# Will this change to a Trainium2 kernel pass its check?

The kernel runs 3 model parts in a row (internlm, longf, tinymoe) on the 8 cores of one Trainium2 chip. It is written with Tile and Bass and kept as a source tree under src/, which a build step joins into one file. The check builds it, runs it in the instruction-level simulator with the race detector on, and compares the outputs with a reference. The source before the change passes.

## The change

~~~diff
--- a/src/common/program.py
+++ b/src/common/program.py
@@ -11,12 +11,11 @@
         self.marks = Marks(tc)
         self.stream = Stream(tc, self.marks)
         self.flips = Banks(self.arena, [0, 1])
-        self.spread = Banks(self.arena, [2, 3, 4, 5])
         self.pairs = Banks(self.arena, [2, 3])
         self.wide = Banks(self.arena, [2, 3, 4, 5], width=2)
         self.turns = Banks(self.arena, [5, 4])
         self.mixes = Banks(self.arena, [5])
-        self.heads = Banks(self.arena, [6, 7])
+        self.heads = Banks(self.arena, [7, 6])
         self.parts = Banks(self.arena, [4, 5])
         self.far = Banks(self.arena, [6, 7])
         self.near = Banks(self.arena, [2, 3])
--- a/src/internlm/attention.py
+++ b/src/internlm/attention.py
@@ -5,7 +5,7 @@
 from src.internlm.config import HEAD, QUERIES, SCALE, TILES
 BANK_TILES = 4
 def score(k, plan, i, g):
-    ring = k.pairs if i < BANK_TILES else k.wide
+    ring = (k.pairs if i else k.parts) if i < BANK_TILES else k.wide
     out = ring.take("score", [P, i + 1, P], F32)
     query, keys = plan.qkT[:, i, g, :], plan.qkT[:, :, QUERIES, :]
     for first in range(0, i + 1, BANK_TILES):
@@ -13,21 +13,23 @@
         k.nc.tensor.matmul(out[:, first:last, :], lhsT=query, rhs=keys[:, first:last, :], start=True, stop=last <= i)
     chain(k.nc, out[:, i, :], [(k.consts.ident[:], k.consts.upto[:])], start=False)
     return out
+def score_heads(k, plan, i):
+    plan.scores[i] = [score(k, plan, i, g)[:].rearrange("t j r -> t (j r)") for g in range(QUERIES)]
 def begin_weights(k, plan, i):
-    scores = [score(k, plan, i, g)[:].rearrange("t j r -> t (j r)") for g in range(QUERIES)]
     tiles = plan.weighted[i] = [plan.weights.take() for _ in range(QUERIES)]
     flat = [t[:].rearrange("t j r -> t (j r)")[:, : (i + 1) * P] for t in tiles]
     plan.scored[i] = flat, plan.small.take()[:]
-    exponents(k.nc, flat, scores, SCALE, plan.scored[i][1])
+    exponents(k.nc, flat, plan.scores[i], SCALE, plan.scored[i][1])
 def end_weights(k, plan, i):
     normalize(k.nc, *plan.scored[i])
 def weigh(k, plan, i):
+    score_heads(k, plan, i)
     begin_weights(k, plan, i)
     end_weights(k, plan, i)
-def flip_weights(k, plan, i):
+def flip_weights(k, plan, i, engines=("dve", "act")):
     count = i + 1
     turned = plan.weightsT.take()
-    for g, engine in enumerate(("dve", "act")):
+    for g, engine in enumerate(engines):
         bank = k.turns.take("turn", [P, count, P], BF16)
         flip(k.nc, bank, [plan.weighted[i][g][:, j, :] for j in range(count)], k.consts.ident)
         copy(k.nc, engine, turned[:, :count, g, :], bank[:])
--- a/src/internlm/loads.py
+++ b/src/internlm/loads.py
@@ -13,7 +13,7 @@
         yield Load(tile, tile[:], k.ins[f"internlm_{name}"][rows, :].rearrange("(i p) e -> p i e", p=P))
 def first_loads(k, plan):
     x = [Load(plan.x[i], plan.x[i][:], k.ins["internlm_x"][i * P : (i + 1) * P, :]) for i in range(TILES)]
-    yield Load(plan.gain_row, plan.gain_row[:], k.ins["internlm_g_a"][:].unsqueeze(0), "scalar")
+    yield Load(plan.gain_raw, plan.gain_raw[:], k.ins["internlm_g_a"][:].rearrange("(p s) -> p s", s=STEPS), "scalar")
     yield x[0]
     yield from projection_loads(k, plan, 0, (1, 2))
     yield x[1]
--- a/src/internlm/output.py
+++ b/src/internlm/output.py
@@ -11,9 +11,9 @@
     bank = banks.take("share", [P, columns.stop - columns.start], F32)
     chain(k.nc, bank[:], [(plan.mixed[i][:, g, :], plan.w_o[:, g, columns]) for g in range(QUERIES)])
     return bank[:]
-def near_part(k, link, plan, i):
+def near_part(k, link, plan, i, engines=("act", "dve")):
     part = plan.near_part.take()
-    for columns, engine in zip(HALVES, ("act", "dve")):
+    for columns, engine in zip(HALVES, engines):
         copy(k.nc, engine, part[:, columns], share(k, k.parts, plan, i, columns))
     rows.scatter(link, plan.near_parts[i][:], part[:])
 def near_sum(k, link, plan, i):
@@ -33,7 +33,7 @@
     part = part[:] if i == 0 else part[:, :, FAR]
     for width, first, count, mine in ((FAR_COLUMNS, READ, BANK_OWNERS, FAR), (NEAR_COLUMNS, 0, CORES // 2, FIRST))[: 2 if i == 0 else 1]:
         for owners, columns in by_owners(first, width, count):
-            bank = share(k, k.parts, plan, i, columns)
+            bank = share(k, k.parts if i == 1 else k.far, plan, i, columns)
             copy(k.nc, engines[n % len(engines)], part[:, owners, mine], bank.rearrange("t (s c) -> t s c", c=width))
             n += 1
     link.scatter(plan.far_parts[i][:], part, "R t S c -> S t R c")
--- a/src/internlm/plan.py
+++ b/src/internlm/plan.py
@@ -1,4 +1,4 @@
-from src.common.arena import A, B, C, D, Ring
+from src.common.arena import A, C, D, Ring
 from src.common.memory import GATHERED, WORK, WORK_END, X_OWN, Y_ALL
 from src.common.types import BF16, CORES, F32, P
 from src.internlm.config import (
@@ -41,16 +41,15 @@
         self.y_far = s.take("y_far", [P, PACK], BF16, "crit2-moe")
         self.far = k.nc.dram_tensor("far", [CORES, P, PACK], BF16)
         self.first_xT = a.sbuf("first_xT", [P, STEPS, P], BF16, A + 8192, "attn1-attn2")
-        self.near_part = Ring(a, "near_part", [P, READ], BF16, B + 33_792, 2, "attn1-attn2")
-        self.far_part = Ring(a, "far_part", [P, CORES, BOTH], BF16, B + 25_600, 2, "proj1-attn2")
+        self.near_part = s.ring("near_part", [P, READ], BF16, 2, "attn1-attn2")
+        self.far_part = Ring(a, "far_part", [P, CORES, BOTH], BF16, A + 28_672, 2, "proj1-attn2")
         self.junk = Ring(a, "junk", [P, WIDTH], BF16, A + 24_576, 1, "load-attn1")
-        self.xg = Ring(a, "xg", [P, WIDTH], BF16, A + 28_672, 2, "load-attn1")
-        self.gain = a.sbuf("gain", [P, WIDTH], BF16, B + 25_600, "load-attn1")
-        self.gain_row = a.sbuf("gain_row", [1, WIDTH], BF16, B + 29_696, "load")
         s = k.area(WORK, WORK_END)
         self.angles = [
             [s.take(name, [P, len(part), HEAD // 2], BF16, "load-attn1") for name in ("cos", "sin")] for part in ANGLE_PARTS
         ]
+        self.gain_raw = s.take("gain_raw", [P, STEPS], BF16, "load")
+        self.gain = s.take("gain", [P, STEPS], F32, "load-attn1")
         self.root = s.take("root", [P, TILES], F32, "load-attn1")
         self.mean_square = s.take("mean_square", [P, TILES], F32, "load-attn1")
         self.raw = s.ring("raw", [P, TURNED, HEAD], BF16, 1, "attn1")
@@ -62,8 +61,8 @@
         self.weightsT = s.ring("weightsT", [P, TILES, QUERIES, P], BF16, 1, "attn1")
         self.small = s.ring("small", [P, 4, QUERIES], F32, 4, "attn1")
         self.mix = k.area(X_OWN, Y_ALL).ring("mix", [P, QUERIES, P], BF16, TILES, "attn1-attn2")
-        self.scaled, self.flipped, self.projected, self.raws, self.heads = {}, {}, {}, {}, {}
-        self.scored, self.weighted, self.mixed = {}, {}, {}
+        self.flipped, self.projected, self.raws, self.heads = {}, {}, {}, {}
+        self.scores, self.scored, self.weighted, self.mixed = {}, {}, {}, {}
     def angles_of(self, i):
         part = next(n for n, tiles in enumerate(ANGLE_PARTS) if i in tiles)
         return [t[:, i - ANGLE_PARTS[part][0], :] for t in self.angles[part]]
--- a/src/internlm/tokens.py
+++ b/src/internlm/tokens.py
@@ -2,18 +2,18 @@
 from src.common.evac import copy
 from src.common.norms import inverse_root, mean_square
 from src.common.pe import flip
-from src.common.types import ALU, BF16, F32, P
-from src.internlm.config import EPS, FAR_COLUMNS, NEAR_COLUMNS, READ, STEPS, WIDTH, spot
+from src.common.types import BF16, P
+from src.internlm.config import CHUNKS, EPS, FAR_COLUMNS, NEAR_COLUMNS, READ, STEPS, WIDTH, spot
 HALF = STEPS // 2
-def spread_gain(k, plan):
-    size = WIDTH // 4
-    for n in range(4):
-        columns, bank = slice(n * size, (n + 1) * size), k.spread.take("gain", [P, size], F32)
-        k.nc.tensor.matmul(bank[:], lhsT=k.consts.row(0, 1, P), rhs=plan.gain_row[:, columns], start=True, stop=True)
-        copy(k.nc, ("dve", "act")[n % 2], plan.gain[:, columns], bank[:])
-def scale_tokens(k, plan, i):
-    plan.scaled[i] = plan.xg.take()
-    k.nc.vector.tensor_tensor(plan.scaled[i][:], plan.x[i][:], plan.gain[:], ALU.mult)
+def widen_gain(k, plan):
+    k.nc.vector.tensor_copy(plan.gain[:], plan.gain_raw[:])
+def scale_weights(k, plan, chunk, weights):
+    size = STEPS // CHUNKS
+    for n in range(size):
+        gain = plan.gain[:, chunk * size + n : chunk * size + n + 1]
+        for w in weights:
+            rows = plan.w[chunk][w][:, n, :]
+            k.nc.vector.tensor_scalar_mul(rows, rows, gain)
 def statistics(k, plan, i, core):
     one = slice(i, i + 1)
     mean_square(k.nc, plan.mean_square[:, one], plan.x[i][:], WIDTH, plan.junk.take()[:])
@@ -24,7 +24,7 @@
         k.nc.gpsimd.tensor_copy(mine[:, FAR_COLUMNS:], plan.x[i][:, bass.ds(core * NEAR_COLUMNS, NEAR_COLUMNS)])
 def flip_tokens(k, plan, i):
     xT = plan.flipped[i] = plan.xT.take() if i else plan.first_xT
-    blocks = plan.scaled[i][:].rearrange("t (p s) -> t s p", s=STEPS)
+    blocks = plan.x[i][:].rearrange("t (p s) -> t s p", s=STEPS)
     for half, engine in enumerate(("dve", "act")):
         bank = k.flips.take("flip", [P, HALF, P], BF16)
         flip(k.nc, bank, [blocks[:, half * HALF + s, :] for s in range(HALF)], k.consts.ident)
--- a/src/longf/near.py
+++ b/src/longf/near.py
@@ -34,11 +34,12 @@
     row_stats(k.nc, scratch[:, 12:14], halves, scratch[:, 0:12])
     standardize(k.nc, [out[:, half] for half in HALVES], halves, scratch[:, 12:14], EPS, scratch[:, 14:17], k.consts.half[:count, :])
 def norm_mid(k, plan):
-    norm_rows(k, plan, plan.near_wide[:], plan.near_out)
+    plan.near_mid = plan.near_wide.take()
+    norm_rows(k, plan, plan.near_mid[:], plan.near_out)
 def flip_mid(k, plan):
     for h, engine in enumerate(("act", "dve")):
         bank = k.flips.take("flip", [P, STEPS // 2, NEAR], BF16)
-        flip(k.nc, bank, cut(plan.near_wide[:, HALVES[h]]), k.consts.ident)
+        flip(k.nc, bank, cut(plan.near_mid[:, HALVES[h]]), k.consts.ident)
         for n in range(STEPS // 2):
             s = h * STEPS // 2 + n
             gain, bias = norm_of(plan, "a", s)
@@ -59,10 +60,11 @@
         chain(k.nc, out[h][:, n * P : (n + 1) * P], [(plan.near_midT[:, s, :], k.consts.eighth[:])], start=False, stop=False)
 def lower(k, link, plan):
     pairs = [(plan.near_hidden[:, f, :], plan.w_down[:, f, :]) for f in range(HIDDEN_STEPS)]
+    part = plan.near_wide.take()
     for h, engine in enumerate(("act", "dve")):
         wide_chain(k, plan.near_down, pairs, False, True, [h])
-        copy(k.nc, engine, plan.near_part[:, HALVES[h]], plan.near_down[h][:])
-    rows.scatter(link, plan.near_parts[:], plan.near_part[:])
+        copy(k.nc, engine, part[:, HALVES[h]], plan.near_down[h][:])
+    rows.scatter(link, plan.near_parts[:], part[:])
 def sum_parts(k, link, plan):
     out = half_tiles(k, "near_sum", NEAR_OWN)
     wide_chain(k, out, [(plan.near_owners[:], plan.near_parts[:])], True, True)
--- a/src/longf/plan.py
+++ b/src/longf/plan.py
@@ -27,19 +27,19 @@
         s = k.area(WORK, WORK_END - 1760)
         self.mix = s.take("mix2", [P, TOKENS], BF16, "attn2-ffn2")
         self.mix_all = s.take("mix2_all", [P, CORES, OWN], BF16, "attn2-ffn2")
-        self.near_wide = s.take("near_wide", [NEAR, WIDTH], BF16, "crit2")
         self.scored, self.weighted, self.flipped = {}, {}, {}
     def _near(self, k):
         a = k.arena
         s = k.area(LATE, LATE + 4096)
         self.xT = s.ring("x2T", [P, STEPS, P], BF16, 2, "attn2-crit2")
+        self.last_xT = a.sbuf("last_x2T", [P, STEPS, P], BF16, WORK_END - 3296, "crit2")
         self.near_mix = s.take("near_mix", [P, NEAR], BF16, "attn2-crit2")
         self.near_owners = s.take("near_owners", [NEAR, NEAR_OWN], BF16, "attn2-crit2")
         self.picks = [s.take("pick", [P, NEAR], BF16, "attn2-crit2") for _ in range(2)]
         s = k.area(LATE + 4096, LATE + 8192)
         self.near_hidden = s.take("near_hidden", [P, HIDDEN_STEPS, NEAR], BF16, "crit2")
         self.near_midT = s.take("near_midT", [P, STEPS, NEAR], BF16, "crit2")
-        self.near_part = s.take("near_part", [NEAR, WIDTH], BF16, "crit2")
+        self.near_wide = s.ring("near_wide", [NEAR, WIDTH], BF16, 1, "crit2")
         s = k.area(D + 3520, D + 8192)
         self.near_mix_all = s.take("near_mix_all", [P, CORES, NEAR], BF16, "load-crit2")
         self.near_parts = s.take("near_parts", [NEAR, WIDTH], BF16, "load-crit2")
@@ -60,8 +60,9 @@
         self.y = s.take("y2", [P, HALF], BF16, "ffn2-out")
         s = k.area(WEIGHTS2 + 4608, WEIGHTS2 + 13_824)
         self.part = [s.take("part2", [P, CORES, STEPS // 2, OWN], BF16, "moe") for _ in range(2)]
-        s = k.area(GATHERED + 12_288, GATHERED + 20_480)
+        s = k.area(GATHERED, GATHERED + 6144)
         self.midT_all = s.take("mid2T_all", [P, CORES, STEPS, OWN], BF16, "ffn2")
+        s = k.area(D + 34_816, D + 36_864)
         self.x_own = s.take("x2_own", [P, HALF], BF16, "ffn2")
         self.eighth = s.take("b_down_eighth", [P, STEPS], F32, "ffn2")
         s = k.area(D + 28_672, D + 36_864)
--- a/src/longf/tokens.py
+++ b/src/longf/tokens.py
@@ -5,7 +5,7 @@
 def rows_of(before, j):
     return before.y_near[FIRST_TILE + j][:]
 def flip_tokens(k, plan, before, j):
-    plan.flipped[j] = plan.xT.take()
+    plan.flipped[j] = plan.xT.take() if j < TILES - 1 else plan.last_xT
     bank = k.flips.take("flip", [P, STEPS, P], BF16)
     flip(k.nc, bank, cut(rows_of(before, j)), k.consts.ident)
     copy(k.nc, "act" if j == TILES - 1 else "dve", plan.flipped[j][:], bank[:])
--- a/src/schedule.py
+++ b/src/schedule.py
@@ -60,8 +60,8 @@
             "load_w_o": lambda: self.load(loads1.output_loads(k, p, self.core)),
             "stats": lambda i: tokens1.statistics(k, p, i, self.pool_core),
             "flip": lambda i: tokens1.flip_tokens(k, p, i),
-            "spread_gain": lambda: tokens1.spread_gain(k, p),
-            "scale": lambda i: tokens1.scale_tokens(k, p, i),
+            "widen_gains": lambda: tokens1.widen_gain(k, p),
+            "scale": lambda c, *weights: tokens1.scale_weights(k, p, c, weights),
             "kv": kv,
             "q": q,
             "raise_heads": lambda i: qkv1.scale_heads(k, p, i),
@@ -76,9 +76,10 @@
             "weigh": lambda i: attention1.weigh(k, p, i),
             "begin_weights": lambda i: attention1.begin_weights(k, p, i),
             "end_weights": lambda i: attention1.end_weights(k, p, i),
-            "flip_weights": lambda i: attention1.flip_weights(k, p, i),
+            "flip_weights": lambda i, *engines: attention1.flip_weights(k, p, i, engines or ("dve", "act")),
+            "score": lambda i: attention1.score_heads(k, p, i),
             "mix": lambda i: attention1.mix_values(k, p, i),
-            "near_part": lambda i: output1.near_part(k, self.link, p, i),
+            "near_part": lambda i, *engines: output1.near_part(k, self.link, p, i, engines or ("act", "dve")),
             "near_sum": lambda i: output1.near_sum(k, self.link, p, i),
             "far_part": lambda i, *engines: output1.far_part(k, self.link, p, i, engines or ("act", "dve")),
             "far_sum": lambda i: output1.far_sum(k, p, i),
@@ -88,9 +89,10 @@
         }
     def longf(self):
         k, p = self.k, self.two
+        def own_links():
+            self.connect([t[:] for t in (p.mix_all, p.midT_all, *p.parts)], 4, "own")
         def last_links():
-            arrivals = (p.mix_all, p.midT_all, *p.parts, self.three.parts, self.three.y_all)
-            self.connect([*(t[:] for t in arrivals), self.one.far[:, :, :]], 8, "last")
+            self.connect([p.midT_all[:], self.three.parts[:], self.three.y_all[:], self.one.far[:, :, :]], 4, "last")
         group = attention2.near_group()
         tile = attention2.tile_group
         near_steps = (
@@ -132,7 +134,7 @@
             "flip2": lambda j: tokens2.flip_tokens(k, p, self.one, j),
             "project2": lambda j: qkv2.project(k, p, j),
             "flip_heads2": lambda j: qkv2.flip_heads(k, p, j),
-            "links": last_links,
+            "links": lambda n: (own_links, last_links)[n](),
             "load_heads": lambda: self.load(loads2.head_loads(k, p, self.pool_core)),
             "load_biases": lambda: self.load(loads2.bias_loads(k, p, self.core)),
             "load_rows": lambda: self.load(loads2.row_loads(k, p)),
--- a/src/score.py
+++ b/src/score.py
@@ -7,7 +7,8 @@
     return lambda *numbers, after=None: Step(name, numbers, after)
 stats = step("stats")
 flip = step("flip")
-spread_gain = step("spread_gain")
+widen_gains = step("widen_gains")
+score = step("score")
 scale = step("scale")
 load_w_o = step("load_w_o")
 kv = step("kv")
@@ -71,35 +72,34 @@
 load_lift = step("load_lift")
 load_lower = step("load_lower")
 INTERNLM = (
-    spread_gain(), wake(20), scale(0), flip(0), stats(0), load_w_o(), load_biases(), load_rows(), load_lift(0, 0),
-    kv(0, 0), scale(1), flip(1), stats(1), kv(0, 1), raise_key(), turn_key(), scale(2), load_heads(),
-    kv(1, 0), kv(1, 1), flip_key(), flip(2), stats(2), q(1, 0), q(1, 1), scale(3), raise_heads(1), turn(1), kv(2, 0),
-    flip(3), stats(3), kv(2, 1), flip_heads(1), q(2, 0), begin_weights(1), q(2, 1), raise_heads(2), end_weights(1), turn(2),
-    kv(3, 0), late_consts(), kv(3, 1), flip_weights(1), q(3, 0), flip_heads(2), mix(1), q(3, 1), raise_heads(3), begin_weights(2), turn(3),
-    near_part(1), q(0, 0), flip_heads(3), end_weights(2), begin_weights(3), flip_weights(2), mix(2), q(0, 1), end_weights(3),
-    flip_weights(3), near_part(2), mix(3), wake(5), near_part(3), raise_query(), turn_query(),
+    wake(36), widen_gains(), flip(0), stats(0), scale(0, 1, 2), load_w_o(), load_biases(), load_rows(), load_lift(0, 0),
+    kv(0, 0), flip(1), stats(1), scale(1, 1, 2), kv(0, 1), raise_key(), turn_key(), load_heads(),
+    kv(1, 0), kv(1, 1), flip_key(), flip(2), stats(2), scale(0, 0), q(1, 0), scale(1, 0), q(1, 1), raise_heads(1), turn(1), kv(2, 0),
+    flip(3), stats(3), kv(2, 1), flip_heads(1), q(2, 0), score(1), begin_weights(1), q(2, 1), raise_heads(2), end_weights(1), turn(2),
+    kv(3, 0), late_consts(), near_consts(), kv(3, 1), flip_weights(1), q(3, 0), flip_heads(2), mix(1), q(3, 1), raise_heads(3),
+    score(2), begin_weights(2), turn(3), near_part(1, "act", "act"), q(0, 0), flip_heads(3), end_weights(2), score(3),
+    flip_weights(2, "act", "act"), begin_weights(3), mix(2), q(0, 1), end_weights(3), flip_weights(3), near_part(2), mix(3), wake(5),
+    near_part(3), raise_query(), turn_query(),
 )
 CROSSING = (
-    near_sum(1), near_sum(2), near_sum(3), mark_sent(1), load_lift(0, 1, after=1), load_lift(1, 1), near_consts(),
-    flip2(0), stats(4), project2(0), flip2(1), scale(4), flip_heads2(0), project2(1), flip_heads2(1), flip2(2), project2(2), flip_heads2(2),
+    near_sum(1), flip(4), near_sum(2), near_sum(3), mark_sent(1), load_lift(0, 1, after=1), load_lower(0),
+    stats(4), flip2(0), project2(0), flip2(1), flip_heads2(0), project2(1), flip_heads2(1), flip2(2), project2(2), flip_heads2(2),
 )
 LONGF = (
-    near_attend(0), near_attend(1), near(0), wake(10), near_attend(2), near_attend(3), mark_sent(2), load_lower(1, after=2),
-    flip(4), kv(4, 0), kv(4, 1), flip_rows(), flip_query(),
-    near(1), q(4, 0), q(4, 1), near(2), near(3), near(4), near(5), near(6),
-    raise_heads(4), turn(4), far_part(1), flip_heads(4), far_part(2),
-    near(7), mark_sent(3), load_lift(1, 0, after=3), load_small(),
-    begin_weights(4), far_part(3), end_weights(4), flip_weights(4), weigh(0), mix(4), near_part(4), flip_weights(0), mix(0), widen_gain(),
+    near_attend(0), near_attend(1), near(0), kv(4, 0), near_attend(2), near_attend(3), mark_sent(2), load_lift(1, after=2), load_small(),
+    kv(4, 1), q(4, 0), q(4, 1), flip_rows(), flip_query(), raise_heads(4), score(0), begin_weights(0),
+    near(1), turn(4), end_weights(0), near(2), far_part(1, "act"), near(3), near(4), near(5), near(6),
+    flip_weights(0), flip_heads(4), mix(0), score(4), begin_weights(4),
+    near(7), mark_sent(3), load_lift(2, 1, after=3), load_lift(2, 0), end_weights(4), flip_weights(4), wake(8), mix(4), widen_gain(),
 )
 TINYMOE = (
-    flip3(), near_sum(4), lift(0, 0), far_part(4), lift(0, 1), far_part(0), load_lift(2, 1), lift(0, 2), flip2(3), project2(3), load_lift(2, 0),
-    far_sum(1), far_sum(2), flip_heads2(3), lift(0, 3), weigh2(0), weigh2(1), flip_weights2(0), mix2(0), far_sum(3),
-    flip_weights2(1), mix2(1), lift(1, 0), weigh2(2), far_sum(4), lift(1, 1), flip_weights2(2), mix2(2), weigh2(3), far_sum(0), load_own(), links(),
-    lift(1, 2), flip_weights2(3), mix2(3), own(0), load_lower(0), load_lift(3),
-    load_lower(2), scales(), send_far(), lift(1, 3), factors(), gate(0), gate(1),
-    spread_norm(0), spread_norm(1), lower(0), lift(2, 0), lift(2, 1), own(1), lift(2, 2), lift(2, 3), own(2), mark_sent(6),
-    load_lift(4, after=6), load_lower(3), load_lower(4), gate(2), lower(1), expert(3), own_lift(0), own_lift(1), own_lift(2),
-    own_lower(0), own_lower(1), own_lower(2), own(3), own_lower(3), own_lower(4), own_lower(5), own(4),
-    store_near(1, 2, 3, 4), store_far(), expert(4), own(5), lower(4), finish(0), own(6), own(7), finish(1), finish(2),
+    flip3(), near_part(4), lift(0, 0), scales(), lift(0, 1), far_part(2), factors(), lift(0, 2), lift(0, 3),
+    load_lift(3), near_sum(4), gate(0), weigh2(0), lift(1, 0), flip_weights2(0), far_part(3), lift(1, 1), mix2(0), weigh2(1),
+    lift(1, 2), flip_weights2(1), far_part(4), lift(1, 3), mix2(1), gate(1), flip2(3), far_part(0), load_lower(1), project2(3), lift(2, 0),
+    flip_heads2(3), lift(2, 1), load_own(), links(0), weigh2(2), weigh2(3), lift(2, 2), flip_weights2(2), lift(2, 3), flip_weights2(3),
+    mix2(2), mix2(3), own(0), load_lower(2), spread_norm(0), gate(2), spread_norm(1), lower(0), load_lift(4), load_lower(3), far_sum(1), far_sum(2), far_sum(3),
+    lower(1), far_sum(4), far_sum(0), own(1), lower(2), load_lower(4), own(2), expert(3), own_lift(0), own_lift(1), own_lift(2),
+    own_lower(0), own_lower(1), own_lower(2), own(3), own_lower(3), own_lower(4), own_lower(5), own(4), links(1), send_far(),
+    store_near(1, 2, 3, 4), expert(4), own(5), store_far(), lower(4), finish(0), own(6), own(7), finish(1), finish(2),
 )
 
--- a/src/tinymoe/plan.py
+++ b/src/tinymoe/plan.py
@@ -5,7 +5,7 @@
 MATRIX = 12_288
 PLACES = (
     (B, "load-moe", B + 2 * MATRIX, "crit2-moe"),
-    (A, "crit2-moe", A + 2 * MATRIX, "attn2-moe"),
+    (A, "crit2-moe", A + 2 * MATRIX, "crit2-moe"),
     (C + MATRIX, "ffn2-moe", C, "moe"),
     (B, "moe2", B + 2 * MATRIX, "moe2"),
     (A, "moe2", A + 2 * MATRIX, "moe2"),
@@ -18,7 +18,7 @@
             self.gate.append(a.sbuf("gate", [P, STEPS, HIDDEN], BF16, lift, lift_life))
             self.up.append(a.sbuf("up", [P, STEPS, HIDDEN], BF16, lift + MATRIX, lift_life))
             self.down.append(a.sbuf("down", [P, HIDDEN_STEPS, WIDTH], BF16, lower, lower_life))
-        s = k.area(WORK + 2048, WORK_END - 1760)
+        s = k.area(WORK + 2048, WORK_END - 3296)
         self.gated = s.ring("gated", [P, HIDDEN_STEPS, TOKENS], F32, 2, "moe-moe2")
         self.lifted = s.ring("lifted", [P, HIDDEN_STEPS, TOKENS], F32, 2, "moe-moe2")
         self.hT = s.take("hT", [P, STEPS, TOKENS], BF16, "moe-moe2")
@@ -37,7 +37,7 @@
         self.gain_raw = s.take("gain3", [P, STEPS // 2, 2], BF16, "attn2-moe2")
         self.gain = s.take("gain3_wide", [P, STEPS // 2, 2], F32, "attn2-moe2")
         self.gates = s.take("gates", [TOKENS, EXPERTS], BF16, "attn2-moe2")
-        s = k.area(GATHERED, GATHERED + 10_240)
+        s = k.area(GATHERED + 6144, GATHERED + 20_480)
         self.parts = s.take("parts3", [TOKENS, CORES, COLUMNS], BF16, "ffn2-out")
         self.y_all = s.take("y3_all", [TOKENS, CORES, COLUMNS], BF16, "ffn2-out")
         self.total = s.take("total3", [TOKENS, COLUMNS], BF16, "ffn2-out")
~~~

## Review

The change moves several SBUF tiles, splits the links step and reorders the score. How does src/common/arena.py place tiles, rings and banks, and what does it check about lifetimes and overlap?

~~~text
$ cat -n src/common/arena.py | sed -n '1,64p'
1	from math import prod
2	from src.common.types import BYTES
3	SLOT = 36_864
4	A, B, C, D = (n * SLOT for n in range(4))
5	SMALL = 4 * SLOT
6	END = 212_800
7	BANK = 2048
8	PHASES = ("load", "attn1", "proj1", "attn2", "crit2", "ffn2", "moe", "moe2", "out")
9	def size_of(shape, dtype):
10	    return -(-prod(shape[1:]) * BYTES[dtype] // 32) * 32
11	class Arena:
12	    def __init__(self, tc, stack):
13	        self.pool = stack.enter_context(tc.sbuf_pool(name="arena", bufs=1))
14	        self.banks = stack.enter_context(tc.psum_pool(name="banks", bufs=1))
15	        self.spots = []
16	        self.count = 0
17	    def fresh(self, name):
18	        self.count += 1
19	        return f"{name}_{self.count}"
20	    def claim(self, name, at, size, life):
21	        first, last = (PHASES.index(x) for x in (life.split("-") * 2)[:2])
22	        assert at % 32 == 0 and at + size <= END, (name, at, size)
23	        for other, lo, hi, since, until in self.spots:
24	            clash = at < hi and lo < at + size and first <= until and since <= last
25	            assert not clash, f"{name} and {other} share bytes"
26	        self.spots.append((name, at, at + size, first, last))
27	    def put(self, name, shape, dtype, at):
28	        label = self.fresh(name)
29	        return self.pool.tile(list(shape), dtype, name=label, tag=label, offset=at)
30	    def sbuf(self, name, shape, dtype, at, life):
31	        self.claim(name, at, size_of(shape, dtype), life)
32	        return self.put(name, shape, dtype, at)
33	    def psum(self, name, shape, dtype, bank):
34	        assert bank + -(-prod(shape[1:]) * BYTES[dtype] // BANK) <= 8, name
35	        label = self.fresh(name)
36	        return self.banks.tile(list(shape), dtype, name=label, tag=label, offset=bank * BANK)
37	class Area:
38	    def __init__(self, arena, start, end):
39	        self.arena, self.at, self.end = arena, start, end
40	    def _room(self, name, shape, dtype, count=1):
41	        at = self.at
42	        self.at += size_of(shape, dtype) * count
43	        assert self.at <= self.end, f"{name} ends at {self.at}, past {self.end}"
44	        return at
45	    def take(self, name, shape, dtype, life):
46	        return self.arena.sbuf(name, shape, dtype, self._room(name, shape, dtype), life)
47	    def ring(self, name, shape, dtype, count, life):
48	        return Ring(self.arena, name, shape, dtype, self._room(name, shape, dtype, count), count, life)
49	class Banks:
50	    def __init__(self, arena, banks, width=1):
51	        self.arena, self.places, self.turn = arena, banks[::width], 0
52	    def take(self, name, shape, dtype):
53	        bank = self.places[self.turn % len(self.places)]
54	        self.turn += 1
55	        return self.arena.psum(name, shape, dtype, bank)
56	class Ring:
57	    def __init__(self, arena, name, shape, dtype, at, count, life):
58	        self.arena, self.name, self.shape, self.dtype, self.at, self.count, self.turn = arena, name, list(shape), dtype, at, count, 0
59	        self.size = size_of(shape, dtype)
60	        arena.claim(name, at, self.size * count, life)
61	    def take(self):
62	        at = self.at + self.size * (self.turn % self.count)
63	        self.turn += 1
64	        return self.arena.put(self.name, self.shape, self.dtype, at)
~~~

src/common/arena.py asserts at lines 22 to 25 that claims with overlapping phases share no bytes. How do the phases connect links and run the steps of the score in src/schedule.py?

~~~text
$ cat -n src/schedule.py | sed -n '1,80p'
1	from contextlib import ExitStack
2	from src import score
3	from src.common.exchange import exchange
4	from src.common.pe import keep_warm
5	from src.common.program import Program
6	from src.common.types import ENGINE, F32, P
7	from src.internlm import attention as attention1
8	from src.internlm import loads as loads1
9	from src.internlm import output as output1
10	from src.internlm import qkv as qkv1
11	from src.internlm import tokens as tokens1
12	from src.internlm.plan import Plan as Plan1
13	from src.longf import attention as attention2
14	from src.longf import loads as loads2
15	from src.longf import near, own
16	from src.longf import params as params2
17	from src.longf import qkv as qkv2
18	from src.longf import tokens as tokens2
19	from src.longf.plan import Plan as Plan2
20	from src.tinymoe import experts as experts3
21	from src.tinymoe import loads as loads3
22	from src.tinymoe import output as output3
23	from src.tinymoe import tokens as tokens3
24	from src.tinymoe.pipeline import Pipeline
25	from src.tinymoe.plan import Plan as Plan3
26	LATER_SENDS = 8
27	class Schedule:
28	    def __init__(self, k):
29	        self.k = k
30	        self.one, self.two, self.three = Plan1(k), Plan2(k), Plan3(k)
31	        self.links = ExitStack()
32	        self.link = self.mark = None
33	        self.steps = self.internlm() | self.longf() | self.tinymoe()
34	    def connect(self, outs, sends, stream=None, spare=0):
35	        self.links.close()
36	        self.link = self.links.enter_context(exchange(self.k.tc, outs, sends, stream, spare))
37	    def play(self, steps):
38	        for step in steps:
39	            self.mark = step.after
40	            self.steps[step.name](*step.numbers)
41	    def load(self, loads):
42	        self.k.stream.load(loads, self.mark)
43	    def begin(self):
44	        self.load(loads1.first_loads(self.k, self.one))
45	        self.core, self.pool_core = self.k.nc.sync.partition_id(), self.k.nc.gpsimd.partition_id()
46	        one, two = self.one, self.two
47	        arrivals = (*one.near_parts.values(), *one.y_near.values(), *one.far_parts, two.near_mix_all, two.near_parts, two.near_out_rows)
48	        self.connect([t[:] for t in arrivals], len(arrivals), spare=LATER_SENDS)
49	    def internlm(self):
50	        k, p = self.k, self.one
51	        def kv(i, c):
52	            if c == 0:
53	                qkv1.open_bank(k, p, i)
54	            qkv1.project(k, p, i, c, (1, 2), c == 0, (i, c) == (0, 1))
55	        def q(i, c):
56	            if (i, c) == (0, 0):
57	                qkv1.open_bank(k, p, i)
58	            qkv1.project(k, p, i, c, (0,), (i, c) == (0, 0), c == 1)
59	        return {
60	            "load_w_o": lambda: self.load(loads1.output_loads(k, p, self.core)),
61	            "stats": lambda i: tokens1.statistics(k, p, i, self.pool_core),
62	            "flip": lambda i: tokens1.flip_tokens(k, p, i),
63	            "spread_gain": lambda: tokens1.spread_gain(k, p),
64	            "scale": lambda i: tokens1.scale_tokens(k, p, i),
65	            "kv": kv,
66	            "q": q,
67	            "raise_heads": lambda i: qkv1.scale_heads(k, p, i),
68	            "raise_key": lambda: qkv1.scale_heads(k, p, 0, qkv1.KEY),
69	            "raise_query": lambda: qkv1.scale_heads(k, p, 0, qkv1.QUERY),
70	            "turn": lambda i: qkv1.turn_heads(k, p, i),
71	            "turn_key": lambda: qkv1.turn_heads(k, p, 0, qkv1.KEY),
72	            "turn_query": lambda: qkv1.turn_heads(k, p, 0, qkv1.QUERY),
73	            "flip_key": lambda: qkv1.flip_heads(k, p, 0, qkv1.KEY),
74	            "flip_query": lambda: qkv1.flip_heads(k, p, 0, qkv1.QUERY),
75	            "flip_heads": lambda i: qkv1.flip_heads(k, p, i),
76	            "weigh": lambda i: attention1.weigh(k, p, i),
77	            "begin_weights": lambda i: attention1.begin_weights(k, p, i),
78	            "end_weights": lambda i: attention1.end_weights(k, p, i),
79	            "flip_weights": lambda i: attention1.flip_weights(k, p, i),
80	            "mix": lambda i: attention1.mix_values(k, p, i),
~~~

The old links step connects seven arrivals with 8 sends under the name last; the change splits them into own and last. Which sends are in src/longf/own.py, and which tiles do they write?

~~~text
$ cat -n src/longf/own.py | sed -n '1,71p'
1	from src.common.evac import copy
2	from src.common.norms import add_parts, scale_and_shift, standardize_pairs
3	from src.common.pe import chain, cut, flip
4	from src.common.types import ALU, BF16, CORES, F32, FN, P
5	from src.longf.config import EPS, HALF, HIDDEN_STEPS, NORMS, OWN, ROW_DOWN, ROW_NORMS, ROW_O, ROWS, ROWS_A_TILE, STEPS, TILES, TOKENS, WORKERS
6	from src.longf.params import norm_of, up_bias
7	BLOCKS = HALF // P
8	LAST = ("g_m", "b_m")
9	def project(k, plan):
10	    out = k.lone.take("out2", [P, HALF], F32)
11	    k.nc.tensor.matmul(out[:], lhsT=k.consts.ident[:], rhs=plan.x_own[:], start=True, stop=False, skip_group_check=True)
12	    pairs = [(k.consts.row(ROW_O, ROWS, OWN), plan.rows[:]), *((plan.mix_all[:, r, :], plan.w_o[:, r, :]) for r in range(WORKERS))]
13	    for n, (lhsT, w) in enumerate(pairs):
14	        for h in range(2):
15	            columns, last = w[:, h * HALF : (h + 1) * HALF], n == len(pairs) - 1
16	            k.nc.tensor.matmul(out[h * OWN : (h + 1) * OWN, :], lhsT=lhsT, rhs=columns, start=False, stop=last, skip_group_check=True)
17	    standardize_pairs(k.nc, plan.wide[:], out[:], EPS, plan.scratch.take(), k.consts.half[:])
18	def gather_mid(k, link, plan):
19	    bank = k.lone.take("flip", [P, BLOCKS, P], BF16)
20	    flip(k.nc, bank, cut(plan.wide[:]), k.consts.ident)
21	    for s in range(STEPS):
22	        h, b = divmod(s, BLOCKS)
23	        gain, bias = norm_of(plan, "a", s)
24	        scale_and_shift(k.nc, ("dve", "act")[h], plan.midT[:, s, :], bank[:, b, h * OWN : (h + 1) * OWN], gain, bias)
25	    link.gather(plan.midT_all[:], plan.midT[:], "R p s t -> S p R s t")
26	    k.nc.vector.tensor_single_scalar(plan.eighth[:], plan.params[:, 0:STEPS, ROW_DOWN], 1.0 / CORES, ALU.mult)
27	def spread_norm(k, plan, n):
28	    out = k.sums.take("spread", [P, HALF], F32)
29	    for h in range(2):
30	        row = k.consts.row(ROW_NORMS + NORMS.index(LAST[n]), ROWS, OWN)
31	        chain(k.nc, out[h * OWN : (h + 1) * OWN, :], [(row, plan.rows[:, h * HALF : (h + 1) * HALF])])
32	    copy(k.nc, "act", plan.norms[:, n, :], out[:])
33	def lift(k, plan, f):
34	    bank = k.own.take("hidden2", [P, TOKENS], F32)
35	    chain(k.nc, bank[:], [(plan.w_up[:, s, f * P : (f + 1) * P], plan.midT_all[:, :, s, :]) for s in range(STEPS)])
36	    k.nc.scalar.activation(plan.hidden[:, f, :], bank[:], FN.Gelu_apprx_tanh, bias=up_bias(plan, f))
37	def lower(k, plan, s):
38	    bank = k.own.take("down2", [P, TOKENS], F32)
39	    chain(k.nc, bank[:], [(plan.w_down[:, f, s * P : (s + 1) * P], plan.hidden[:, f, :]) for f in range(HIDDEN_STEPS)])
40	    sums, bias = bank[:].rearrange("p (r t) -> p r t", t=OWN), plan.eighth[:, s : s + 1]
41	    part = plan.part[s // BLOCKS][:, :, s % BLOCKS, :]
42	    if s % 2:
43	        k.nc.scalar.activation(part, sums, FN.Identity, bias=bias)
44	    else:
45	        k.nc.vector.tensor_scalar_add(part, sums, bias)
46	def scatter_parts(link, plan, h):
47	    link.scatter(plan.parts[h][:], plan.part[h][:].rearrange("p r s t -> p r (s t)"), "R p S c -> S p R c")
48	def add(k, plan):
49	    for h in range(2):
50	        out = plan.total[:, h * BLOCKS : (h + 1) * BLOCKS, :].rearrange("p s t -> p (s t)")
51	        add_parts(k.nc, out, plan.parts[h][:])
52	def finish(k, plan):
53	    bank = k.lone.take("rows", [P, BLOCKS, P], F32)
54	    for s in range(STEPS):
55	        h, b = divmod(s, BLOCKS)
56	        pairs = [(t[:, s, :], k.consts.ident[:]) for t in (plan.midT, plan.total)]
57	        chain(k.nc, bank[h * OWN : (h + 1) * OWN, b, :], pairs)
58	    standardize_pairs(k.nc, plan.wide[:], bank[:].rearrange("p b c -> p (b c)"), EPS, plan.scratch.take(), k.consts.half[:])
59	    for out, op, n in ((plan.wide, ALU.mult, 0), (plan.y, ALU.add, 1)):
60	        k.nc.vector.tensor_tensor(out[:], plan.wide[:], plan.norms[:, n, :], op)
61	def send(link, plan):
62	    y = plan.y[:].rearrange("p (s t) -> p s t", s=STEPS)
63	    plan.landed = link.to_first([plan.midT_all[:]], [(lambda rank: plan.midT_all[:, rank], y)])
64	def store_output(k, plan):
65	    tiles = k.outs[1][:, :].rearrange("(j r t) (h c) -> h j t r c", j=TILES, t=ROWS_A_TILE, h=2)
66	    for h, queue in enumerate((k.nc.scalar, k.nc.sync)):
67	        for j in range(TILES):
68	            at = h * OWN + j * ROWS_A_TILE
69	            mine = slice(at, at + ROWS_A_TILE)
70	            queue.dma_start(out=tiles[h, j][:, 0, :], in_=plan.y[mine, :])
71	            queue.dma_start(out=tiles[h, j][:, 1:, :], in_=plan.midT_all[mine, 1:].rearrange("p r s t -> p r (s t)"))
~~~

own.py lines 61 to 71 receive the final rows in midT_all. The change places tiles of tinymoe by GATHERED, WORK and the table PLACES. Which tiles does src/tinymoe/plan.py take there, how large and for which phases?

~~~text
$ cat -n src/tinymoe/plan.py | sed -n '1,44p'
1	from src.common.arena import A, B, C, D
2	from src.common.memory import GATHERED, WORK, WORK_END
3	from src.common.types import BF16, CORES, F32, P
4	from src.tinymoe.config import COLUMNS, EXPERTS, HIDDEN, HIDDEN_STEPS, SOURCE_WIDTH, STEPS, TOKENS, WIDTH
5	MATRIX = 12_288
6	PLACES = (
7	    (B, "load-moe", B + 2 * MATRIX, "crit2-moe"),
8	    (A, "crit2-moe", A + 2 * MATRIX, "attn2-moe"),
9	    (C + MATRIX, "ffn2-moe", C, "moe"),
10	    (B, "moe2", B + 2 * MATRIX, "moe2"),
11	    (A, "moe2", A + 2 * MATRIX, "moe2"),
12	)
13	class Plan:
14	    def __init__(self, k):
15	        a = k.arena
16	        self.gate, self.up, self.down = [], [], []
17	        for lift, lift_life, lower, lower_life in PLACES:
18	            self.gate.append(a.sbuf("gate", [P, STEPS, HIDDEN], BF16, lift, lift_life))
19	            self.up.append(a.sbuf("up", [P, STEPS, HIDDEN], BF16, lift + MATRIX, lift_life))
20	            self.down.append(a.sbuf("down", [P, HIDDEN_STEPS, WIDTH], BF16, lower, lower_life))
21	        s = k.area(WORK + 2048, WORK_END - 1760)
22	        self.gated = s.ring("gated", [P, HIDDEN_STEPS, TOKENS], F32, 2, "moe-moe2")
23	        self.lifted = s.ring("lifted", [P, HIDDEN_STEPS, TOKENS], F32, 2, "moe-moe2")
24	        self.hT = s.take("hT", [P, STEPS, TOKENS], BF16, "moe-moe2")
25	        self.root = s.take("root3", [P, TOKENS], F32, "moe-moe2")
26	        self.factor = s.take("factor", [P, EXPERTS, TOKENS], F32, "moe-moe2")
27	        source = SOURCE_WIDTH // P
28	        d = k.area(D + 3520, GATHERED)
29	        self.scale = d.take("scale3", [TOKENS, 1], F32, "moe")
30	        self.high = d.take("high", [TOKENS, 1], BF16, "moe")
31	        self.low = d.take("low", [TOKENS, 1], F32, "moe")
32	        self.scales = d.take("scales", [TOKENS, 2, TOKENS], BF16, "moe")
33	        self.yT = d.take("yT", [P, source, TOKENS], BF16, "moe-moe2")
34	        self.squares = d.take("squares", [P, source, TOKENS], BF16, "moe")
35	        self.hidden = k.area(D, D + 1536).ring("hidden3", [P, HIDDEN_STEPS, TOKENS], BF16, 2, "moe-moe2")
36	        s = k.area(WORK_END - 128, WORK_END)
37	        self.gain_raw = s.take("gain3", [P, STEPS // 2, 2], BF16, "attn2-moe2")
38	        self.gain = s.take("gain3_wide", [P, STEPS // 2, 2], F32, "attn2-moe2")
39	        self.gates = s.take("gates", [TOKENS, EXPERTS], BF16, "attn2-moe2")
40	        s = k.area(GATHERED, GATHERED + 10_240)
41	        self.parts = s.take("parts3", [TOKENS, CORES, COLUMNS], BF16, "ffn2-out")
42	        self.y_all = s.take("y3_all", [TOKENS, CORES, COLUMNS], BF16, "ffn2-out")
43	        self.total = s.take("total3", [TOKENS, COLUMNS], BF16, "ffn2-out")
44	        self.part = a.sbuf("part3", [TOKENS, WIDTH], BF16, C, "moe2-out")
~~~

gate(2) now precedes lower(0) with a two-slot hidden ring. How are the phases played in src/schedule.py?

~~~text
$ cat -n src/schedule.py | sed -n '158,194p'
158	        def step(x):
159	            hidden[x] = pipeline.step(k, p, x, hidden[x - 1], self.sums)
160	        def lower(x):
161	            if x == 0:
162	                self.sums = experts3.output_banks(k)
163	            experts3.lower(k, p, x, hidden[x], self.sums)
164	        last_steps = (
165	            lambda: (output3.partial(k, p, self.sums), output3.scatter(self.link, p)),
166	            lambda: output3.finish(k, self.link, p),
167	            lambda: self.link.collect(
168	                [self.two.landed, p.landed],
169	                lambda: (own.store_output(k, self.two), output3.store(k, p)),
170	                ENGINE.SP,
171	                ENGINE.Activation,
172	            ),
173	        )
174	        return {
175	            "load_small": lambda: self.load(loads3.small_loads(k, p)),
176	            "load_lift": lambda x, *which: self.load(loads3.lift_loads(k, p, x, which or (0, 1))),
177	            "load_lower": lambda x: self.load(loads3.lower_loads(k, p, x)),
178	            "widen_gain": lambda: k.nc.scalar.copy(p.gain[:], p.gain_raw[:]),
179	            "flip3": lambda: tokens3.flip_tokens(k, p, self.two),
180	            "scales": lambda: tokens3.scales(k, p),
181	            "factors": lambda: tokens3.factors(k, p),
182	            "lift": lift,
183	            "gate": gate,
184	            "lower": lower,
185	            "expert": step,
186	            "finish": lambda n: last_steps[n](),
187	        }
188	def run(tc, ins, outs, stack):
189	    with tc.manual_schedule():
190	        s = Schedule(Program(tc, ins, outs, stack))
191	        s.begin()
192	        for steps in (score.INTERNLM, score.CROSSING, score.LONGF, score.TINYMOE):
193	            s.play(steps)
194	        s.links.close()
~~~

schedule.py lines 191 to 193 play the steps in score order. How do docs describe pool tiles at explicit offsets that overlap?

~~~text
$ grep -rnE 'offset=|overlapping tile|stale|another tile|released tile|overwritten|share bytes|same bytes' docs
(library or docs, not printed)
~~~

The grep pointed to lines 29 and 48 to 64 of docs/trainium-docs/programming-models/02-tile.md, on offsets that overlap and on stops of the compile. What does a first write wait for there?

~~~text
$ cat -n docs/trainium-docs/programming-models/02-tile.md | sed -n '44,68p'
(library or docs, not printed)
~~~

Lines 48 to 64 of 02-tile.md say a first write waits for the last use of tiles written earlier on its bytes. The new score adds lower(2) before expert(3), which had no such step. Does Pipeline.step in src/tinymoe/pipeline.py itself lower the previous expert?

~~~text
$ cat -n src/tinymoe/pipeline.py | sed -n '1,37p'
1	from src.common.types import ALU, FN, P
2	from src.tinymoe.config import HIDDEN_STEPS, TOKENS
3	from src.tinymoe.experts import lift_banks, lift_matrix, lower
4	WIDE = [P, HIDDEN_STEPS, TOKENS]
5	class Pipeline:
6	    def __init__(self, tc):
7	        self.lifted, self.scaled, self.opened, self.closed, self.lowered = (
8	            tc.alloc_semaphore(f"expert_{name}") for name in ("lifted", "scaled", "opened", "closed", "lowered")
9	        )
10	    def step(self, k, plan, x, before, sums):
11	        nc = k.nc
12	        banks, gated, lifted, hidden = lift_banks(k), plan.gated.take(), plan.lifted.take(), plan.hidden.take()
13	        matrices = (plan.gate[x], plan.up[x])
14	        done = {
15	            (self.lifted, 2): list(matrices),
16	            (self.scaled, 2): [*banks, plan.root, plan.factor],
17	            (self.opened, 1): [],
18	            (self.closed, 1): [gated, lifted, hidden],
19	            (self.lowered, 1): [plan.down[x - 1], before, *sums, plan.hT],
20	        }
21	        with k.tc.tile_critical(name=f"expert_{x}", done=done):
22	            for w, bank in zip(matrices, banks):
23	                lift_matrix(k, plan, w, bank, range(HIDDEN_STEPS)).then_inc(self.lifted, 1)
24	            lower(k, plan, x - 1, before, sums).then_inc(self.lowered, 1)
25	            self._open(nc, plan, x, banks, gated, lifted, hidden)
26	        return hidden
27	    def _open(self, nc, plan, x, banks, gated, lifted, hidden):
28	        root, factor = (t.unsqueeze(1).to_broadcast(WIDE) for t in (plan.root[:], plan.factor[:, x, :]))
29	        nc.vector.wait_ge(self.lifted, 1)
30	        nc.vector.tensor_tensor(gated[:], banks[0][:], root, ALU.mult).then_inc(self.scaled, 1)
31	        nc.scalar.wait_ge(self.scaled, 1)
32	        nc.scalar.activation(gated[:], gated[:], FN.Silu).then_inc(self.opened, 1)
33	        nc.vector.wait_ge(self.lifted, 2)
34	        nc.vector.tensor_tensor(lifted[:], banks[1][:], factor, ALU.mult).then_inc(self.scaled, 1)
35	        nc.vector.wait_ge(self.scaled, 2)
36	        nc.vector.wait_ge(self.opened, 1)
37	        nc.vector.tensor_tensor(hidden[:], gated[:], lifted[:], ALU.mult).then_inc(self.closed, 1)
~~~

Pipeline.step lowers expert x - 1 itself at line 24, so expert(3) lowers expert 2, which the new lower(2) has lowered already. Does lower in src/tinymoe/experts.py accumulate into the output banks, so that a second call adds expert 2 twice?

~~~text
$ cat -n src/tinymoe/experts.py | sed -n '1,41p'
1	from src.common.pe import chain
2	from src.common.types import ALU, F32, FN, P
3	from src.tinymoe.config import BANK_COLUMNS, EXPERTS, HIDDEN_STEPS, SOURCE_WIDTH, STEPS, TOKENS, WIDTH
4	def lift_banks(k, count=2):
5	    return [k.lifts.take("lift", [P, HIDDEN_STEPS, TOKENS], F32) for _ in range(count)]
6	def lift_matrix(k, plan, w, bank, steps):
7	    for f in steps:
8	        last = chain(k.nc, bank[:, f, :], [(w[:, s, f * P : (f + 1) * P], plan.hT[:, s, :]) for s in range(STEPS)])
9	    return last
10	def lift(k, plan, x, quarter, sums):
11	    which, half = divmod(quarter, 2)
12	    if half == 0:
13	        sums += lift_banks(k, 1)
14	    lift_matrix(k, plan, (plan.gate, plan.up)[which][x], sums[which], (2 * half, 2 * half + 1))
15	def gate(k, plan, x, sums):
16	    nc = k.nc
17	    gated, lifted, hidden = plan.gated.take(), plan.lifted.take(), plan.hidden.take()
18	    wide = [P, HIDDEN_STEPS, TOKENS]
19	    nc.vector.tensor_tensor(gated[:], sums[0][:], plan.root[:].unsqueeze(1).to_broadcast(wide), ALU.mult)
20	    nc.scalar.activation(gated[:], gated[:], FN.Silu)
21	    nc.vector.tensor_tensor(lifted[:], sums[1][:], plan.factor[:, x, :].unsqueeze(1).to_broadcast(wide), ALU.mult)
22	    nc.vector.tensor_tensor(hidden[:], gated[:], lifted[:], ALU.mult)
23	    return hidden
24	def lower(k, plan, x, hidden, sums):
25	    if x == EXPERTS - 1:
26	        for c, bank in enumerate(sums):
27	            residual(k, plan, c, bank)
28	    for c, bank in enumerate(sums):
29	        for f in range(HIDDEN_STEPS):
30	            columns = plan.down[x][:, f, c * BANK_COLUMNS : (c + 1) * BANK_COLUMNS]
31	            first, last = (x, f) == (0, 0), (x, f) == (EXPERTS - 1, HIDDEN_STEPS - 1)
32	            end = k.nc.tensor.matmul(bank[:], lhsT=hidden[:, f, :], rhs=columns, start=first, stop=last, skip_group_check=True)
33	    return end
34	def residual(k, plan, c, bank):
35	    for at in range(0, BANK_COLUMNS, 2 * P):
36	        s = (c * BANK_COLUMNS + at) // (2 * P) % (SOURCE_WIDTH // (2 * P))
37	        for b in range(2):
38	            out = bank[:, at + b : at + 2 * P : 2]
39	            k.nc.tensor.matmul(out, lhsT=plan.yT[:, 2 * s + b, :], rhs=k.consts.eighth[:], start=False, stop=False, skip_group_check=True)
40	def output_banks(k):
41	    return [k.arena.psum("down3", [TOKENS, BANK_COLUMNS], F32, bank) for bank in (1, 6, 7)][: WIDTH // BANK_COLUMNS]
~~~

experts.py lines 28 to 32 accumulate with start only for expert 0, so the added lower(2) and expert(3) both add expert 2. Does the passing score in src/score.py lower expert 2 only through expert(3)?

~~~text
$ cat -n src/score.py | sed -n '72,104p'
72	load_lower = step("load_lower")
73	INTERNLM = (
74	    spread_gain(), wake(20), scale(0), flip(0), stats(0), load_w_o(), load_biases(), load_rows(), load_lift(0, 0),
75	    kv(0, 0), scale(1), flip(1), stats(1), kv(0, 1), raise_key(), turn_key(), scale(2), load_heads(),
76	    kv(1, 0), kv(1, 1), flip_key(), flip(2), stats(2), q(1, 0), q(1, 1), scale(3), raise_heads(1), turn(1), kv(2, 0),
77	    flip(3), stats(3), kv(2, 1), flip_heads(1), q(2, 0), begin_weights(1), q(2, 1), raise_heads(2), end_weights(1), turn(2),
78	    kv(3, 0), late_consts(), kv(3, 1), flip_weights(1), q(3, 0), flip_heads(2), mix(1), q(3, 1), raise_heads(3), begin_weights(2), turn(3),
79	    near_part(1), q(0, 0), flip_heads(3), end_weights(2), begin_weights(3), flip_weights(2), mix(2), q(0, 1), end_weights(3),
80	    flip_weights(3), near_part(2), mix(3), wake(5), near_part(3), raise_query(), turn_query(),
81	)
82	CROSSING = (
83	    near_sum(1), near_sum(2), near_sum(3), mark_sent(1), load_lift(0, 1, after=1), load_lift(1, 1), near_consts(),
84	    flip2(0), stats(4), project2(0), flip2(1), scale(4), flip_heads2(0), project2(1), flip_heads2(1), flip2(2), project2(2), flip_heads2(2),
85	)
86	LONGF = (
87	    near_attend(0), near_attend(1), near(0), wake(10), near_attend(2), near_attend(3), mark_sent(2), load_lower(1, after=2),
88	    flip(4), kv(4, 0), kv(4, 1), flip_rows(), flip_query(),
89	    near(1), q(4, 0), q(4, 1), near(2), near(3), near(4), near(5), near(6),
90	    raise_heads(4), turn(4), far_part(1), flip_heads(4), far_part(2),
91	    near(7), mark_sent(3), load_lift(1, 0, after=3), load_small(),
92	    begin_weights(4), far_part(3), end_weights(4), flip_weights(4), weigh(0), mix(4), near_part(4), flip_weights(0), mix(0), widen_gain(),
93	)
94	TINYMOE = (
95	    flip3(), near_sum(4), lift(0, 0), far_part(4), lift(0, 1), far_part(0), load_lift(2, 1), lift(0, 2), flip2(3), project2(3), load_lift(2, 0),
96	    far_sum(1), far_sum(2), flip_heads2(3), lift(0, 3), weigh2(0), weigh2(1), flip_weights2(0), mix2(0), far_sum(3),
97	    flip_weights2(1), mix2(1), lift(1, 0), weigh2(2), far_sum(4), lift(1, 1), flip_weights2(2), mix2(2), weigh2(3), far_sum(0), load_own(), links(),
98	    lift(1, 2), flip_weights2(3), mix2(3), own(0), load_lower(0), load_lift(3),
99	    load_lower(2), scales(), send_far(), lift(1, 3), factors(), gate(0), gate(1),
100	    spread_norm(0), spread_norm(1), lower(0), lift(2, 0), lift(2, 1), own(1), lift(2, 2), lift(2, 3), own(2), mark_sent(6),
101	    load_lift(4, after=6), load_lower(3), load_lower(4), gate(2), lower(1), expert(3), own_lift(0), own_lift(1), own_lift(2),
102	    own_lower(0), own_lower(1), own_lower(2), own(3), own_lower(3), own_lower(4), own_lower(5), own(4),
103	    store_near(1, 2, 3, 4), store_far(), expert(4), own(5), lower(4), finish(0), own(6), own(7), finish(1), finish(2),
104	)
~~~

The passing score, lines 94 to 104, has lower(0), lower(1) and lower(4), and leaves experts 2 and 3 to expert(3) and expert(4); the changed score keeps both steps and adds lower(2). Does the check report wrong values in the MoE output, as a twice-added expert 2 suggests?

## Verdict

1. The change moves tiles, splits the last link, swaps head banks, folds the gain into the weights and adds lower(2) before expert(3).
2. Values: pipeline.py line 24 lowers expert x - 1, so expert(3) lowers expert 2. The old score had no lower(2). experts.py lines 28 to 32 start only at expert 0 and otherwise accumulate. Expert 2 is now added twice. This weighs most.
3. gate(2) now precedes lower(0) with a two-slot hidden ring: the vector write waits for lower(0), while spread_norm(1) between them evacuates on the scalar engine. Likely no cycle.
4. The build likely succeeds and the MoE output is wrong.

Forecast: wrong values.

## The check

~~~text
tile_stack_internlm_longf_tinymoe.py: 40 modules, 1563 lines
Relative error of output 0 in the simulator: 4.060e-03
Relative error of output 1 in the simulator: 7.092e-03
Relative error of output 2 in the simulator: 1.039e-01
E   AssertionError: relative error 1.039090e-01 > 2e-2 in output 2
E   assert 0.10390903034485746 < 0.02
1 failed
~~~

## Finding the cause

The check did report wrong values: output 2 is off by 1.039e-01 against a limit of 2e-2, while outputs 0 and 1 are at 4.060e-03 and 7.092e-03. Does the third output agree once the added lower(2) is gone and expert(3) alone lowers expert 2?

In the changed TINYMOE the step lower(2) stands between own(1) and load_lower(4), ahead of expert(3). Pipeline.step in src/tinymoe/pipeline.py lowers the previous expert at line 24, so expert(3) lowers expert 2 too. lower in src/tinymoe/experts.py, lines 28 to 32, passes start=True only for expert 0 and otherwise accumulates into the three down3 banks. The product of hidden[2] and down[2] is therefore added twice, while experts 0, 1, 3 and 4 are added once. The line of the change that adds lower(2) to src/score.py set it off.

~~~diff
--- a/src/score.py
+++ b/src/score.py
@@ -98,7 +98,7 @@
     lift(1, 2), flip_weights2(1), far_part(4), lift(1, 3), mix2(1), gate(1), flip2(3), far_part(0), load_lower(1), project2(3), lift(2, 0),
     flip_heads2(3), lift(2, 1), load_own(), links(0), weigh2(2), weigh2(3), lift(2, 2), flip_weights2(2), lift(2, 3), flip_weights2(3),
     mix2(2), mix2(3), own(0), load_lower(2), spread_norm(0), gate(2), spread_norm(1), lower(0), load_lift(4), load_lower(3), far_sum(1), far_sum(2), far_sum(3),
-    lower(1), far_sum(4), far_sum(0), own(1), lower(2), load_lower(4), own(2), expert(3), own_lift(0), own_lift(1), own_lift(2),
+    lower(1), far_sum(4), far_sum(0), own(1), load_lower(4), own(2), expert(3), own_lift(0), own_lift(1), own_lift(2),
     own_lower(0), own_lower(1), own_lower(2), own(3), own_lower(3), own_lower(4), own_lower(5), own(4), links(1), send_far(),
     store_near(1, 2, 3, 4), expert(4), own(5), store_far(), lower(4), finish(0), own(6), own(7), finish(1), finish(2),
 )
~~~

The build likely succeeds and the kernel likely passes: output 2 should fall below the limit of 2e-2, because each expert is then added once, and outputs 0 and 1 should stay near 4.060e-03 and 7.092e-03, since the removed step touched neither.

~~~text
tile_stack_internlm_longf_tinymoe.py: 40 modules, 1563 lines
Relative error of output 0 in the simulator: 4.060e-03
Relative error of output 1 in the simulator: 7.092e-03
Relative error of output 2 in the simulator: 7.997e-03
1 passed
~~~

## Why

The change adds the step lower(2) to TINYMOE in src/score.py and keeps expert(3). Pipeline.step in src/tinymoe/pipeline.py lowers expert x - 1 at line 24, so expert(3) lowers expert 2 as well. In src/tinymoe/experts.py, lines 28 to 32, the matmuls set start only at the first step of expert 0 and otherwise accumulate, so the product of hidden[2] and down[2] enters the down3 banks twice. The changed kernel gave a relative error of 1.039e-01 in output 2, against a limit of 2e-2; with only lower(2) removed, it gave 7.997e-03 and passed.

In the two orders that passed, lower steps added experts 0, 1 and 4, and expert(3) and expert(4) added 2 and 3, each once; the order that added expert 2 by both routes failed.

Read before the verdict: src/common/arena.py:1-64, src/schedule.py:1-80, src/longf/own.py:1-71, src/tinymoe/plan.py:1-44, src/schedule.py:158-194, docs/trainium-docs/programming-models/02-tile.md:44-68, src/tinymoe/pipeline.py:1-37, src/tinymoe/experts.py:1-41, src/score.py:72-104.
